# Will this change to a Trainium2 kernel pass its check?

The kernel runs 3 model parts in a row (bitnet, griffin, tinyllama) on the 8 cores of one Trainium2 chip. It is written with Tile and Bass and kept as a source tree under src/, which a build step joins into one file. The check builds it, runs it in the instruction-level simulator with the race detector on, and compares the outputs with a reference. The source before the change passes.

## The change

~~~diff
--- a/src/bitnet/attend.py
+++ b/src/bitnet/attend.py
@@ -3,7 +3,7 @@
 from src.bitnet.rope import rotate, turn_tables, values
 from src.common.arena import narrow
 from src.common.lines import section
-from src.common.softmax import soften
+from src.common.softmax import divide, exps, peaks, soften
 OP = mybir.AluOpType
 SPANS = (0, 128, 384)
 TURNED = (0, 320, 512)
@@ -19,18 +19,20 @@
     n = f.pe.up(inst)
     s.finish(f.pe, n, *halves, m.hT, bank)
     return n
-def score(f, m, s, head, rotated):
+def score(f, m, s, head, rotated=0):
     nc, q = f.nc, (m.q0, m.q1)[head % 2]
-    nc.tensor.wait_ge(f.dve.sem, rotated)
+    if rotated:
+        nc.tensor.wait_ge(f.dve.sem, rotated)
     for (t0, n), out in zip(TILES, score_rows(f, head)):
         keys = t0 + n
         nc.tensor.matmul(out, lhsT=q[:, t0 : t0 + n], rhs=m.k[:, :keys], start=True, stop=False)
         inst = nc.tensor.matmul(out[:, t0:keys], lhsT=f.consts.ident[:n, :n], rhs=f.consts.causal[:n, :n], start=False, stop=True)
     n = f.pe.up(inst)
     s.finish(f.pe, n, q, m.k, f.consts.ident, f.consts.causal, f.banks[2 * (head % 2)], f.banks[2 * (head % 2) + 1])
-def turn(f, m, s, head, soft):
+def turn(f, m, s, head, soft=0):
     nc, p, pT = f.nc, (m.p0, m.p1)[head % 2], (m.pT0, m.pT1)[head % 2]
-    nc.tensor.wait_ge(f.dve.sem, soft)
+    if soft:
+        nc.tensor.wait_ge(f.dve.sem, soft)
     view = narrow(f.banks[6], 576)
     for r, (r0, rn) in enumerate(TILES):
         for t in range(r, 3):
@@ -56,29 +58,44 @@
     nc.vector.wait_ge(f.pe.sem, n)
     n = f.dve.up(nc.vector.tensor_copy(out=out[:], in_=bank[:, :320]))
     s.finish(f.dve, n, out, bank)
+def bufs(m, head):
+    return ((m.swap0, m.t10, m.t20, m.q0), (m.swap1, m.t11, m.t21, m.q1))[head % 2]
+def softmax_of(f, m, head):
+    p, peak, total, inv = ((m.p0, m.peak0, m.sum0, m.inv0), (m.p1, m.peak1, m.sum1, m.inv1))[head % 2]
+    groups = [(n, 0, [(r, p[:n, at : at + r.shape[1]])]) for r, at, (_, n) in zip(score_rows(f, head), SPANS, TILES)]
+    return groups, peak, total, inv, [p, *f.banks[2 * (head % 2) : 2 * (head % 2) + 2]]
 def first(f, m, w, rides):
     with section(f, "bitnet_attend0") as s:
         made = turn_tables(f, m, s)
-        rotate(f, m, s, f.banks[3], m.swap1, m.t11, m.t21, m.k, tables=made, scale=SCALE)
+        free = rotate(f, m, s, f.banks[3], *bufs(m, 1)[:3], m.k, tables=made, scale=SCALE)
         ready = project(f, m, w, s, 0)
-        f.stream.issue(s, rides, after=(f.pe, ready))
+        f.stream.issue(s, rides)
         values(f, m, s)
-        rotated = rotate(f, m, s, f.banks[4], m.swap0, m.t10, m.t20, m.q0, ready=ready)
-        project(f, m, w, s, 1)
+        rotated = rotate(f, m, s, f.banks[4], *bufs(m, 0), ready=ready)
+        ready = project(f, m, w, s, 1)
         score(f, m, s, 0, rotated)
-def step(f, m, w, i, rides):
+        rotate(f, m, s, f.banks[5], *bufs(m, 1), ready=ready, free=free)
+def step(f, m, w, i):
     with section(f, f"bitnet_attend{i}") as s:
-        p, peak, total, inv = ((m.p0, m.peak0, m.sum0, m.inv0), (m.p1, m.peak1, m.sum1, m.inv1))[(i + 1) % 2]
-        if i < 3:
-            project(f, m, w, s, i + 1)
-        f.stream.issue(s, rides)
-        rows = [(n, 0, [(r, p[:n, at : at + r.shape[1]])]) for r, at, (_, n) in zip(score_rows(f, i - 1), SPANS, TILES)]
-        soft = soften(f, s, rows, peak, total, inv, [p, *f.banks[2 * ((i + 1) % 2) : 2 * ((i + 1) % 2) + 2]])
-        if i < 4:
-            bufs = ((m.swap0, m.t10, m.t20, m.q0), (m.swap1, m.t11, m.t21, m.q1))[i % 2]
-            rotated = rotate(f, m, s, f.banks[4 + i % 2], *bufs)
+        ready = project(f, m, w, s, i + 1)
+        soft = soften(f, s, *softmax_of(f, m, i - 1))
         turned = turn(f, m, s, i - 1, soft)
-        if i < 4:
-            score(f, m, s, i, rotated)
+        score(f, m, s, i)
+        rotate(f, m, s, f.banks[4 + (i + 1) % 2], *bufs(m, i + 1), ready=ready)
         mix(f, m, s, i - 1, turned)
+def last_softmaxes(f, m):
+    with section(f, "bitnet_attend3") as s:
+        score(f, m, s, 3)
+        scored = f.pe.at
+        two, three = softmax_of(f, m, 2), softmax_of(f, m, 3)
+        ready2 = peaks(f, s, two[0], two[1])
+        f.nc.vector.wait_ge(f.pe.sem, scored)
+        ready3 = peaks(f, s, three[0], three[1])
+        done2 = exps(f, s, two[0], ready2, two[1], two[2], two[4])
+        done3 = exps(f, s, three[0], ready3, three[1], three[2], three[4])
+        divide(f, s, two[0], done2, two[2], two[3], two[4])
+        divide(f, s, three[0], done3, three[2], three[3], three[4])
+def last_values(f, m, head):
+    with section(f, f"bitnet_attend_mix{head}") as s:
+        mix(f, m, s, head, turn(f, m, s, head))
 
--- a/src/bitnet/gate_up.py
+++ b/src/bitnet/gate_up.py
@@ -15,13 +15,13 @@
     for k in range(count):
         inst = f.nc.tensor.matmul(f.banks[j][:, :320], lhsT=stationary(t, k, j), rhs=z[:, k, :], start=first and k == 0, stop=last and k == count - 1)
     return inst
-def run(f, b, w, own, rides):
+def run(f, b, w, rides):
     nc = f.nc
     with section(f, "bitnet_gate") as s:
         for j in ORDER:
             inst = feed(f, b, w, j, 0, True, False)
             if j == ORDER[0]:
-                landed = f.stream.issue(s, own + rides, after=(f.pe, f.pe.up(inst)))[: len(own)]
+                f.stream.issue(s, rides, after=(f.pe, f.pe.up(inst)))
         c, total = f.consts, f.banks[7]
         parts = [(total[:, :320], c.ones32[:], (0, 320)), (total[:, :160], c.parity[:, 0, :], (320, 160)), (total[:, 160:320], c.parity[:, 1, :], (320, 160))]
         nc.scalar.wait_ge(f.pe.sem, spread(f, parts, b.stats))
@@ -30,9 +30,6 @@
         s.finish(f.pe, f.pe.at, b.stats, c.ones32, c.parity)
         nc.vector.wait_ge(f.act.sem, normed)
         for i, j in enumerate(ORDER):
-            if i < 2:
-                for line, count in landed[i::2]:
-                    nc.tensor.wait_ge(line.sem, count)
             feed(f, b, w, j, 1, False, False)
             ready = f.pe.up(feed(f, b, w, j, 2, False, True))
             if i % 2 or j == 6:
--- a/src/bitnet/lift.py
+++ b/src/bitnet/lift.py
@@ -29,13 +29,15 @@
         scale_tables(f, m)
         s.finish(f.pe, f.pe.at, *x, c.ident, w.wkv0, w.wkv1, f.banks[3], f.banks[6], m.hT)
         s.finish(f.act, f.act.at, m.junk, m.ss, m.rs, c.eps, *x)
-        s.finish(f.dve, f.dve.at, m.hT, m.ss, m.sum0, m.sum1, f.vectors.first_cols, *f.banks[:3])
+        s.finish(f.dve, f.dve.at, m.hT, f.vectors.first_cols, *f.banks[:3])
         s.finish(f.pool, f.pool.at, m.cs, m.css, m.rs)
+def clear(f, m):
+    with section(f, "bitnet_clear") as s:
+        for t in (m.ss, m.sum0, m.sum1):
+            f.dve.up(f.nc.vector.memset(t[:], 1.0))
+        s.finish(f.dve, f.dve.at, m.ss, m.sum0, m.sum1)
 def squares(f, m, x):
     nc = f.nc
-    f.dve.up(nc.vector.memset(m.sum0[:], 1.0))
-    f.dve.up(nc.vector.memset(m.sum1[:], 1.0))
-    nc.scalar.wait_ge(f.dve.sem, f.dve.up(nc.vector.memset(m.ss[:], 1.0)))
     for t, (_, n) in enumerate(TILES):
         if t:
             nc.scalar.wait_ge(f.act.sem, f.act.at)
--- a/src/bitnet/rope.py
+++ b/src/bitnet/rope.py
@@ -14,10 +14,12 @@
     s.finish(f.pe, f.pe.at, m.css, f.consts.ident)
     s.finish(f.act, n, f.banks[0])
     return n
-def rotate(f, m, s, bank, swap, t1, t2, out, ready=0, tables=0, scale=None):
+def rotate(f, m, s, bank, swap, t1, t2, out, ready=0, tables=0, free=0, scale=None):
     nc = f.nc
     if ready:
         nc.scalar.wait_ge(f.pe.sem, ready)
+    if free:
+        nc.scalar.wait_ge(f.dve.sem, free)
     f.act.up(nc.scalar.copy(out=swap[0:64, :], in_=bank[64:128, :320]))
     n = f.act.up(nc.scalar.copy(out=swap[64:128, :], in_=bank[0:64, :320]))
     nc.vector.wait_ge(f.act.sem, max(n, tables))
--- a/src/common/ids.py
+++ b/src/common/ids.py
@@ -1,8 +1,8 @@
 class Ids:
     def __init__(self, nc):
         self.nc, self.kept = nc, {}
-    def read_all(self):
-        for engine in (self.nc.tensor, self.nc.vector, self.nc.scalar):
+    def read(self, *engines):
+        for engine in engines:
             self.pid(engine)
     def pid(self, engine):
         key = str(engine.engine)
--- a/src/common/softmax.py
+++ b/src/common/softmax.py
@@ -1,6 +1,6 @@
 from concourse import mybir
 ACT, OP, X = mybir.ActivationFunctionType, mybir.AluOpType, mybir.AxisListType.X
-def soften(f, s, groups, peak, total, inv, used, part=None):
+def peaks(f, s, groups, peak, part=None):
     nc, ready = f.nc, []
     for i, (n, scored, spans) in enumerate(groups):
         if scored:
@@ -14,24 +14,35 @@
         ready.append(at)
     if part is None:
         ready = [at] * len(groups)
+    return ready
+def exps(f, s, groups, ready, peak, total, used, part=None):
+    nc, done = f.nc, []
     for i, (n, _, spans) in enumerate(groups):
         nc.scalar.wait_ge(f.dve.sem, ready[i])
         for k, (score, p) in enumerate(spans):
             out = total[:n, i : i + 1] if len(spans) == 1 else part[:n, 4 * i + 2 + k : 4 * i + 3 + k]
-            ready[i] = f.act.up(nc.scalar.activation(out=p, in_=score, func=ACT.Exp, bias=peak[:n, i : i + 1], accum_out=out))
+            at = f.act.up(nc.scalar.activation(out=p, in_=score, func=ACT.Exp, bias=peak[:n, i : i + 1], accum_out=out))
+        done.append(at)
+    s.finish(f.act, f.act.at, peak, total if part is None else part, *used)
+    return done
+def divide(f, s, groups, done, total, inv, used, part=None):
+    nc = f.nc
     for i, (n, _, spans) in enumerate(groups):
         if len(spans) > 1:
-            nc.vector.wait_ge(f.act.sem, ready[i])
-            f.dve.up(nc.vector.tensor_reduce(out=total[:n, i : i + 1], in_=part[:n, 4 * i + 2 : 4 * i + 4], axis=X, op=OP.add))
-    nc.vector.wait_ge(f.act.sem, f.act.at)
-    nc.vector.wait_ge(f.dve.sem, f.dve.at)
+            nc.vector.wait_ge(f.act.sem, done[i])
+            at = f.dve.up(nc.vector.tensor_reduce(out=total[:n, i : i + 1], in_=part[:n, 4 * i + 2 : 4 * i + 4], axis=X, op=OP.add))
+    nc.vector.wait_ge(f.act.sem, done[-1])
+    if part is not None:
+        nc.vector.wait_ge(f.dve.sem, at)
     n = f.dve.up(nc.vector.reciprocal(out=inv[:, : len(groups)], in_=total[:, : len(groups)]))
     nc.vector.wait_ge(f.dve.sem, n)
     for i, (n, _, spans) in enumerate(groups):
         for _, p in spans:
             f.dve.up(nc.vector.tensor_scalar(out=p, in0=p, scalar1=inv[:n, i : i + 1], scalar2=None, op0=OP.mult))
-    tensors = [peak, total, *used] + ([part] if part is not None else [])
-    s.finish(f.act, f.act.at, *tensors)
-    s.finish(f.dve, f.dve.at, inv, *tensors)
+    s.finish(f.dve, f.dve.at, total, inv, *used, *([part] if part is not None else []))
     return f.dve.at
+def soften(f, s, groups, peak, total, inv, used, part=None):
+    ready = peaks(f, s, groups, peak, part)
+    done = exps(f, s, groups, ready, peak, total, used, part)
+    return divide(f, s, groups, done, total, inv, used, part)
 
--- a/src/common/stream.py
+++ b/src/common/stream.py
@@ -1,5 +1,5 @@
 from src.common.lines import Line, section
-RING = 4
+RING = 8
 class Stream:
     def __init__(self, f):
         self.f = f
--- /dev/null
+++ b/src/common/tables.py
@@ -0,0 +1,9 @@
+from src.common.lines import section
+LOGS = "natural_log_exp_and_others"
+CURVES = "gelu_apprx_tanh_and_others"
+def load(f, name):
+    f.nc.scalar.preload_act_table_set(name)
+def load_alone(f, name):
+    with section(f, "tables"):
+        load(f, name)
+
--- a/src/griffin/branches.py
+++ b/src/griffin/branches.py
@@ -1,6 +1,7 @@
 from concourse import mybir
 from src.common.lines import section
 from src.common.norm import inverse_root, spread
+from src.common.tables import CURVES, load
 from src.common.vectors import col, cols
 from src.griffin.config import WIDTH
 from src.griffin.feed import feed
@@ -22,6 +23,7 @@
         nc.vector.wait_ge(f.act.sem, normed)
         for i in (0, 1):
             convolve(f, g, s, i, ready[i])
+        load(f, CURVES)
         ready = [f.pe.up(feed(f, outs[2 + i], w.wy1, i, g.xG1, False, True)) for i in (0, 1)]
         s.finish(f.pe, f.pe.at, w.wu0, w.wy0, w.wu1, w.wy1, g.xG0, g.xG1)
         for i in (0, 1):
--- a/src/griffin/gate_up.py
+++ b/src/griffin/gate_up.py
@@ -1,6 +1,7 @@
 from concourse import mybir
 from src.common.lines import section
 from src.common.norm import inverse_root, spread
+from src.common.tables import CURVES, LOGS, load
 from src.griffin.config import WIDTH
 from src.griffin.feed import feed
 ACT, OP = mybir.ActivationFunctionType, mybir.AluOpType
@@ -15,6 +16,7 @@
                 f.stream.issue(s, rides, after=(f.pe, f.pe.up(inst)))
         nc.scalar.wait_ge(f.pe.sem, spread(f, [(outs[7], c.ones32[:], (0, 256))], g.stats))
         normed = inverse_root(f, g.rbc[:], outs[7], WIDTH)
+        load(f, CURVES)
         s.finish(f.pe, f.pe.at, g.stats, c.ones32)
         nc.vector.wait_ge(f.act.sem, normed)
         for n, j in enumerate(ORDER):
@@ -26,6 +28,7 @@
                 leave(f, g, s, n // 2, ready)
         s.finish(f.pe, ready, w.wmg0, w.wmu0, w.wmg1, w.wmu1, g.zG0, g.zG1)
         s.finish(f.act, f.act.at, c.eps)
+        load(f, LOGS)
 def leave(f, g, s, i, ready):
     nc = f.nc
     t, gel, v = ((g.t0, g.gel0, g.v0), (g.t1, g.gel1, g.v1))[i % 2]
--- a/src/griffin/gates.py
+++ b/src/griffin/gates.py
@@ -1,5 +1,6 @@
 from concourse import mybir
 from src.common.lines import section
+from src.common.tables import LOGS, load
 from src.griffin.feed import feed
 ACT, OP = mybir.ActivationFunctionType, mybir.AluOpType
 FLOOR = 2.0**-60
@@ -18,32 +19,35 @@
             nc.scalar.wait_ge(f.pe.sem, ready[j])
             f.act.up(nc.scalar.activation(out=out[:, j % 2, :], in_=f.banks[j][:, :256], func=ACT.Tanh, bias=half[:, j % 2 : j % 2 + 1], scale=0.5))
         s.finish(f.act, f.act.at, g.half_r, g.half_i, *f.banks[:4])
-        opened = f.act.at
-        for i in (0, 1):
-            one(f, g, s, i, opened)
-def one(f, g, s, i, opened):
-    nc = f.nc
-    keep, rest, open_, feed_, trail = (t[:, i, :] for t in (g.keep, g.rest, g.open, g.feed, g.trail))
-    u, m = (g.u0, g.u1)[i], (g.m0, g.m1)[i]
-    soft = g.soft[:, i : i + 1]
+        recur(f, g, s)
+def recur(f, g, s):
+    nc, opened = f.nc, f.act.at
+    load(f, LOGS)
+    us, ms = (g.u0, g.u1), (g.m0, g.m1)
+    keep, rest, gate, feeds, trail = ([t[:, i, :] for i in (0, 1)] for t in (g.keep, g.rest, g.open, g.feed, g.trail))
     nc.scalar.wait_ge(f.act.sem, opened)
-    kept = f.act.up(nc.scalar.activation(out=keep, in_=keep, func=ACT.Exp, scale=soft, bias=soft))
-    nc.vector.wait_ge(f.act.sem, kept)
-    at = f.dve.up(nc.vector.scalar_tensor_tensor(out=rest, in0=keep, scalar=-1.0, in1=keep, op0=OP.mult, op1=OP.mult))
-    nc.vector.wait_ge(f.dve.sem, at)
-    at = f.dve.up(nc.vector.tensor_scalar(out=rest, in0=rest, scalar1=1.0, scalar2=FLOOR, op0=OP.add, op1=OP.max))
-    nc.scalar.wait_ge(f.dve.sem, at)
-    n = f.act.up(nc.scalar.activation(out=rest, in_=rest, func=ACT.Ln))
-    nc.scalar.wait_ge(f.act.sem, n)
-    n = f.act.up(nc.scalar.activation(out=rest, in_=rest, func=ACT.Exp, scale=0.5, bias=f.consts.lnhalf[:]))
-    at = f.dve.up(nc.vector.scalar_tensor_tensor(out=feed_, in0=open_, scalar=1.0, in1=u[:], op0=OP.add, op1=OP.mult))
-    nc.vector.wait_ge(f.act.sem, n)
-    nc.vector.wait_ge(f.dve.sem, at)
-    at = f.dve.up(nc.vector.tensor_tensor(out=feed_, in0=feed_, in1=rest, op=OP.mult))
-    nc.vector.wait_ge(f.dve.sem, at)
-    at = f.dve.up(nc.vector.tensor_tensor_scan(out=trail, data0=keep, data1=feed_, initial=0.0, op0=OP.mult, op1=OP.add))
-    nc.vector.wait_ge(f.dve.sem, at)
-    at = f.dve.up(nc.vector.tensor_tensor(out=m[:], in0=trail, in1=g.side[:, i, :], op=OP.mult))
-    s.finish(f.act, n, g.soft, f.consts.lnhalf)
-    s.finish(f.dve, at, u, m, g.keep, g.rest, g.open, g.feed, g.trail, g.side)
+    kept = [f.act.up(nc.scalar.activation(out=k, in_=k, func=ACT.Exp, scale=g.soft[:, i : i + 1], bias=g.soft[:, i : i + 1])) for i, k in enumerate(keep)]
+    nc.vector.wait_ge(f.act.sem, opened)
+    for i in (0, 1):
+        opened = f.dve.up(nc.vector.scalar_tensor_tensor(out=feeds[i], in0=gate[i], scalar=1.0, in1=us[i][:], op0=OP.add, op1=OP.mult))
+    ready = []
+    for i in (0, 1):
+        nc.vector.wait_ge(f.act.sem, kept[i])
+        at = f.dve.up(nc.vector.scalar_tensor_tensor(out=rest[i], in0=keep[i], scalar=-1.0, in1=keep[i], op0=OP.mult, op1=OP.mult))
+        nc.vector.wait_ge(f.dve.sem, at)
+        at = f.dve.up(nc.vector.tensor_scalar(out=rest[i], in0=rest[i], scalar1=1.0, scalar2=FLOOR, op0=OP.add, op1=OP.max))
+        nc.scalar.wait_ge(f.dve.sem, at)
+        nc.scalar.wait_ge(f.act.sem, f.act.up(nc.scalar.activation(out=rest[i], in_=rest[i], func=ACT.Ln)))
+        ready.append(f.act.up(nc.scalar.activation(out=rest[i], in_=rest[i], func=ACT.Exp, scale=0.5, bias=f.consts.lnhalf[:])))
+    for i in (0, 1):
+        nc.vector.wait_ge(f.act.sem, ready[i])
+        nc.vector.wait_ge(f.dve.sem, opened)
+        at = f.dve.up(nc.vector.tensor_tensor(out=feeds[i], in0=feeds[i], in1=rest[i], op=OP.mult))
+        nc.vector.wait_ge(f.dve.sem, at)
+        at = f.dve.up(nc.vector.tensor_tensor_scan(out=trail[i], data0=keep[i], data1=feeds[i], initial=0.0, op0=OP.mult, op1=OP.add))
+        nc.vector.wait_ge(f.dve.sem, at)
+        at = f.dve.up(nc.vector.tensor_tensor(out=ms[i][:], in0=trail[i], in1=g.side[:, i, :], op=OP.mult))
+        s.finish(f.dve, at, us[i], ms[i])
+    s.finish(f.act, f.act.at, g.soft, f.consts.lnhalf)
+    s.finish(f.dve, at, g.keep, g.rest, g.open, g.feed, g.trail, g.side)
 
--- a/src/schedule.py
+++ b/src/schedule.py
@@ -2,7 +2,7 @@
 from src.bitnet import loads as bitnet_loads
 from src.bitnet.config import SPEC as BITNET_SPEC
 from src.bitnet.plan import BACK, FRONT, WEIGHTS
-from src.common import consts, vectors, warm
+from src.common import consts, tables, vectors, warm
 from src.common.exchange import gather
 from src.common.frame import ORDERED
 from src.griffin import branches, gates, prepare
@@ -37,67 +37,73 @@
         griffin(f, b, g, gw, e, t, tw)
         tinyllama(f, e, t, tw)
 def bitnet(f, m, b, w, g, gw):
-    out, hidden, lower = bitnet_loads.out_weights(f, w), bitnet_loads.gate_weights(f, w), bitnet_loads.down_weights(f, w)
-    f.stream.load("bitnet_tokens", bitnet_loads.tokens(f, m) + [vectors.first_load(f)] + bitnet_loads.tables(f, m), engine=f.nc.scalar)
+    f.stream.load("bitnet_tokens", [vectors.first_load(f)] + bitnet_loads.tokens(f, m))
+    tables.load_alone(f, tables.LOGS)
+    f.stream.load("bitnet_tables", bitnet_loads.tables(f, m), engine=f.nc.scalar)
+    consts.make(f)
+    lift.clear(f, m)
+    f.ids.read(f.nc.tensor, f.nc.vector)
     f.stream.load("bitnet_heads", bitnet_loads.heads(f, w))
-    consts.make(f)
-    f.ids.read_all()
-    warm.wait(f, "start", 16)
     vectors.turn(f, True)
     lift.run(f, m, w)
     mixed = [t[:] for t in (m.mixG0, m.mixG1, m.mixG2, m.mixG3)]
+    mine = (m.mix0, m.mix1, m.mix2, m.mix3)
     with gather(f, mixed) as wire:
-        attend.first(f, m, w, bitnet_loads.own_columns(f, m) + out)
-        rides = ([vectors.rest_load(f)], hidden[:2], [], [])
-        for i in (1, 2, 3, 4):
-            if i == 4:
-                mix_out.early(f, m, w, 0)
-                mix_out.early(f, m, w, 1)
-            attend.step(f, m, w, i, rides[i - 1])
-            wire.send(mixed[i - 1], (m.mix0, m.mix1, m.mix2, m.mix3)[i - 1][:], EACH)
+        attend.first(f, m, w, bitnet_loads.own_columns(f, m) + [vectors.rest_load(f)] + bitnet_loads.out_weights(f, w))
+        f.stream.load("bitnet_hidden", bitnet_loads.gate_weights(f, w))
+        for i in (1, 2):
+            attend.step(f, m, w, i)
+            wire.send(mixed[i - 1], mine[i - 1][:], EACH)
+        down.clear_repeats(f, w)
+        f.stream.load("bitnet_down", bitnet_loads.down_weights(f, w))
+        attend.last_softmaxes(f, m)
+        f.stream.load("griffin_branches", griffin_loads.branches(f, gw))
+        for h in (2, 3):
+            mix_out.early(f, m, w, h - 2)
+            attend.last_values(f, m, h)
+            wire.send(mixed[h], mine[h][:], EACH)
     lift.turn_own(f, m)
     vectors.turn(f, False)
-    down.clear_repeats(f, w)
     with gather(f, [b.zG0[:], b.zG1[:], b.zG2[:], b.stats[:]]) as wire:
         mix_out.early(f, m, w, 2)
         mix_out.last(f, m, b, w)
         for landing, z in ((b.zG0, b.z0), (b.zG1, b.z1), (b.zG2, b.z2)):
             wire.send(landing[:], z[:], EACH)
         wire.send(b.stats[:], b.row[:1, :], ROW)
-    warm.wait(f, "z", 6)
+    warm.wait(f, "z", 4)
     low, high = b.remG[:64, 1:9, :], b.remG[64:, 0:8, :]
     with gather(f, [b.hidG0[:], b.hidG1[:], b.hidG2[:], low, high]) as wire:
-        gate_up.run(f, b, w, hidden[2:], lower + griffin_loads.gate_r(f, gw))
+        gate_up.run(f, b, w, griffin_loads.gate_r(f, gw) + griffin_loads.hidden(f, gw))
         for landing, hid in ((b.hidG0, b.hid0), (b.hidG1, b.hid1), (b.hidG2, b.hid2)):
             wire.send(landing[:], hid[:], EACH)
         wire.send(low, b.rem[:64, :], EACH)
         wire.send(high, b.rem[:64, :], EACH)
     prepare.run(f, g)
-    warm.wait(f, "hid", 8)
+    warm.wait(f, "hid", 10)
     with gather(f, [g.xG0[:], g.xG1[:], g.stats[:]]) as wire:
-        down.run(f, b, w, g, griffin_loads.branches(f, gw) + griffin_loads.gate_i(f, gw))
+        down.run(f, b, w, g, griffin_loads.gate_i(f, gw) + griffin_loads.out(f, gw))
         wire.send(g.xG0[:], g.z0[:], EACH)
         wire.send(g.xG1[:], g.z1[:], EACH)
         wire.send(g.stats[:], g.row[:1, :], ROW)
 def griffin(f, b, g, w, e, t, tw):
-    hidden = griffin_loads.hidden(f, w)
     k, v = tiny_loads.past(f, e)
     warm.wait(f, "x0", 14, bank=6)
     with gather(f, [g.uG0[:], g.uG1[:]]) as wire:
-        branches.run(f, g, w, griffin_loads.out(f, w) + hidden[:1])
+        branches.run(f, g, w, griffin_loads.down(f, w))
         wire.send(g.uG0[:], g.u0[:], EACH)
         wire.send(g.uG1[:], g.u1[:], EACH)
     back = f.place("bitnet_back", hand_back.PLAN)
     hand_back.turn(f, b, back)
     warm.wait(f, "u", 14)
     with gather(f, [g.mG0[:], g.mG1[:]]) as wire:
-        gates.run(f, g, w, hidden[1:2] + [k])
+        gates.run(f, g, w, [k])
         wire.send(g.mG0[:], g.m0[:], EACH)
         wire.send(g.mG1[:], g.m1[:], EACH)
     tiny_prepare.mask(f, e)
-    warm.wait(f, "m", 36)
+    f.ids.read(f.nc.scalar)
+    warm.wait(f, "m", 24)
     with gather(f, [g.zG0[:], g.zG1[:], g.stats[:]]) as wire:
-        griffin_mix_out.run(f, g, w, (b.y0, b.y1), hidden[2:])
+        griffin_mix_out.run(f, g, w, (b.y0, b.y1), [])
         wire.send(g.zG0[:], g.zb0[:], EACH)
         wire.send(g.zG1[:], g.zb1[:], EACH)
         wire.send(g.stats[:], g.row[:1, :], ROW)
@@ -109,7 +115,7 @@
     warm.wait(f, "z1", 18)
     landings = [x[:] for x in (g.hidG0, g.hidG1, g.hidG2, g.hidG3)]
     with gather(f, landings) as wire:
-        griffin_gate_up.run(f, g, w, griffin_loads.down(f, w) + tiny_loads.keys_values(f, tw) + tiny_loads.queries(f, tw))
+        griffin_gate_up.run(f, g, w, [v] + tiny_loads.keys_values(f, tw) + tiny_loads.queries(f, tw))
         for landing, hid in zip(landings, (g.hid0, g.hid1, g.hid2, g.hid3)):
             wire.send(landing, hid[:], EACH)
     hand_back.store(f, own, shared)
@@ -117,7 +123,7 @@
     tiny_prepare.rotation(f, t)
     warm.wait(f, "hid2", 18)
     with gather(f, [t.xG[:], e.stats[:]]) as wire:
-        griffin_down.run(f, g, w, e, [v] + tiny_loads.out(f, tw))
+        griffin_down.run(f, g, w, e, tiny_loads.out(f, tw))
         wire.send(t.xG[:], e.z[:], "R p j t -> S p R j t")
         wire.send(e.stats[:], e.row[:1, :], ROW)
     residual.turn(f, g, e)
~~~

## Review

The change moves waits in softmax, rope and attend, enlarges RING in the stream and moves loads. What does the old attention do line by line, and which waits stood before the reads of the score banks?

~~~text
$ cat -n src/bitnet/attend.py | sed -n '1,80p'
1	from concourse import mybir
2	from src.bitnet.config import SCALE, TILES
3	from src.bitnet.rope import rotate, turn_tables, values
4	from src.common.arena import narrow
5	from src.common.lines import section
6	from src.common.softmax import soften
7	OP = mybir.AluOpType
8	SPANS = (0, 128, 384)
9	TURNED = (0, 320, 512)
10	def score_rows(f, head):
11	    a, b = f.banks[2 * (head % 2)], f.banks[2 * (head % 2) + 1]
12	    return a[:, 0:128], a[:, 128:384], b[:64, 0:320]
13	def project(f, m, w, s, head):
14	    bank, halves = f.banks[4 + head % 2], (w.wq0, w.wq1, w.wq2, w.wq3)[2 * (head // 2) :][:2]
15	    for k in range(20):
16	        t = halves[k // 10]
17	        at = 128 * (head % 2)
18	        inst = f.nc.tensor.matmul(bank[:, :320], lhsT=t[:, k % 10, at : at + 128], rhs=m.hT[:, k, :], start=k == 0, stop=k == 19)
19	    n = f.pe.up(inst)
20	    s.finish(f.pe, n, *halves, m.hT, bank)
21	    return n
22	def score(f, m, s, head, rotated):
23	    nc, q = f.nc, (m.q0, m.q1)[head % 2]
24	    nc.tensor.wait_ge(f.dve.sem, rotated)
25	    for (t0, n), out in zip(TILES, score_rows(f, head)):
26	        keys = t0 + n
27	        nc.tensor.matmul(out, lhsT=q[:, t0 : t0 + n], rhs=m.k[:, :keys], start=True, stop=False)
28	        inst = nc.tensor.matmul(out[:, t0:keys], lhsT=f.consts.ident[:n, :n], rhs=f.consts.causal[:n, :n], start=False, stop=True)
29	    n = f.pe.up(inst)
30	    s.finish(f.pe, n, q, m.k, f.consts.ident, f.consts.causal, f.banks[2 * (head % 2)], f.banks[2 * (head % 2) + 1])
31	def turn(f, m, s, head, soft):
32	    nc, p, pT = f.nc, (m.p0, m.p1)[head % 2], (m.pT0, m.pT1)[head % 2]
33	    nc.tensor.wait_ge(f.dve.sem, soft)
34	    view = narrow(f.banks[6], 576)
35	    for r, (r0, rn) in enumerate(TILES):
36	        for t in range(r, 3):
37	            t0, n = TILES[t]
38	            at = SPANS[t] + r0
39	            out = view[:rn, TURNED[r] + t0 - r0 : TURNED[r] + t0 - r0 + n]
40	            inst = nc.tensor.transpose(out, p[:n, at : at + rn], f.consts.ident[:n, :n])
41	    n = f.pe.up(inst)
42	    s.finish(f.pe, n, p, f.consts.ident)
43	    nc.scalar.wait_ge(f.pe.sem, n)
44	    f.act.up(nc.scalar.copy(out=pT[:, :512], in_=view[:, :512]))
45	    n = f.act.up(nc.scalar.copy(out=pT[:64, 512:576], in_=view[:64, 512:576]))
46	    s.finish(f.act, n, f.banks[6])
47	    return n
48	def mix(f, m, s, head, turned):
49	    nc, pT, bank, out = f.nc, (m.pT0, m.pT1)[head % 2], f.banks[7], (m.mix0, m.mix1, m.mix2, m.mix3)[head]
50	    nc.tensor.wait_ge(f.act.sem, turned)
51	    for r, (r0, rn) in enumerate(TILES):
52	        span = 320 - r0
53	        inst = nc.tensor.matmul(bank[:, r0:320], lhsT=m.v[:rn, r, :], rhs=pT[:rn, TURNED[r] : TURNED[r] + span], start=r == 0, stop=r == 2)
54	    n = f.pe.up(inst)
55	    s.finish(f.pe, n, pT, m.v)
56	    nc.vector.wait_ge(f.pe.sem, n)
57	    n = f.dve.up(nc.vector.tensor_copy(out=out[:], in_=bank[:, :320]))
58	    s.finish(f.dve, n, out, bank)
59	def first(f, m, w, rides):
60	    with section(f, "bitnet_attend0") as s:
61	        made = turn_tables(f, m, s)
62	        rotate(f, m, s, f.banks[3], m.swap1, m.t11, m.t21, m.k, tables=made, scale=SCALE)
63	        ready = project(f, m, w, s, 0)
64	        f.stream.issue(s, rides, after=(f.pe, ready))
65	        values(f, m, s)
66	        rotated = rotate(f, m, s, f.banks[4], m.swap0, m.t10, m.t20, m.q0, ready=ready)
67	        project(f, m, w, s, 1)
68	        score(f, m, s, 0, rotated)
69	def step(f, m, w, i, rides):
70	    with section(f, f"bitnet_attend{i}") as s:
71	        p, peak, total, inv = ((m.p0, m.peak0, m.sum0, m.inv0), (m.p1, m.peak1, m.sum1, m.inv1))[(i + 1) % 2]
72	        if i < 3:
73	            project(f, m, w, s, i + 1)
74	        f.stream.issue(s, rides)
75	        rows = [(n, 0, [(r, p[:n, at : at + r.shape[1]])]) for r, at, (_, n) in zip(score_rows(f, i - 1), SPANS, TILES)]
76	        soft = soften(f, s, rows, peak, total, inv, [p, *f.banks[2 * ((i + 1) % 2) : 2 * ((i + 1) % 2) + 2]])
77	        if i < 4:
78	            bufs = ((m.swap0, m.t10, m.t20, m.q0), (m.swap1, m.t11, m.t21, m.q1))[i % 2]
79	            rotated = rotate(f, m, s, f.banks[4 + i % 2], *bufs)
80	        turned = turn(f, m, s, i - 1, soft)
~~~

What do rotate, turn_tables and values in src/bitnet/rope.py wait for, and which count does rotate return?

~~~text
$ cat -n src/bitnet/rope.py | sed -n '1,49p'
1	from concourse import mybir
2	from src.bitnet.config import TILES
3	from src.common.arena import narrow
4	OP = mybir.AluOpType
5	def turn_tables(f, m, s):
6	    nc = f.nc
7	    view = narrow(f.banks[0], 640).rearrange("p (i t) -> p i t", i=2)
8	    for i in (0, 1):
9	        for t, (t0, n) in enumerate(TILES):
10	            inst = nc.tensor.transpose(view[:, i, t0 : t0 + n], m.css[:n, i, t, :], f.consts.ident[:n, :n])
11	    n = f.pe.up(inst)
12	    nc.scalar.wait_ge(f.pe.sem, n)
13	    n = f.act.up(nc.scalar.copy(out=m.turns[:], in_=view))
14	    s.finish(f.pe, f.pe.at, m.css, f.consts.ident)
15	    s.finish(f.act, n, f.banks[0])
16	    return n
17	def rotate(f, m, s, bank, swap, t1, t2, out, ready=0, tables=0, scale=None):
18	    nc = f.nc
19	    if ready:
20	        nc.scalar.wait_ge(f.pe.sem, ready)
21	    f.act.up(nc.scalar.copy(out=swap[0:64, :], in_=bank[64:128, :320]))
22	    n = f.act.up(nc.scalar.copy(out=swap[64:128, :], in_=bank[0:64, :320]))
23	    nc.vector.wait_ge(f.act.sem, max(n, tables))
24	    cos, sin = m.turns[:, 0, :], m.turns[:, 1, :]
25	    if scale is None:
26	        f.dve.up(nc.vector.tensor_tensor(out=t2[:], in0=swap[:], in1=sin, op=OP.mult))
27	        n = f.dve.up(nc.vector.tensor_tensor(out=t1[:], in0=bank[:, :320], in1=cos, op=OP.mult))
28	    else:
29	        f.dve.up(nc.vector.scalar_tensor_tensor(out=t2[:], in0=swap[:], scalar=scale, in1=sin, op0=OP.mult, op1=OP.mult))
30	        n = f.dve.up(nc.vector.scalar_tensor_tensor(out=t1[:], in0=bank[:, :320], scalar=scale, in1=cos, op0=OP.mult, op1=OP.mult))
31	    s.finish(f.dve, n, bank)
32	    nc.vector.wait_ge(f.dve.sem, n)
33	    n = f.dve.up(nc.vector.tensor_tensor(out=out[:], in0=t1[:], in1=t2[:], op=OP.add))
34	    s.finish(f.dve, n, swap, t1, t2, out, m.turns)
35	    return n
36	def values(f, m, s):
37	    nc = f.nc
38	    view = narrow(f.banks[7], 384).rearrange("p (t e) -> p t e", t=3)
39	    f.act.up(nc.scalar.copy(out=m.vT[:], in_=f.banks[6][:, :320]))
40	    s.finish(f.act, f.act.at, f.banks[6])
41	    nc.tensor.wait_ge(f.act.sem, f.act.at)
42	    for t, (t0, n) in enumerate(TILES):
43	        inst = nc.tensor.transpose(view[:n, t, :], m.vT[:, t0 : t0 + n], f.consts.ident[:])
44	    n = f.pe.up(inst)
45	    s.finish(f.pe, n, m.vT, f.consts.ident)
46	    nc.vector.wait_ge(f.pe.sem, n)
47	    for t, (_, n) in enumerate(TILES):
48	        f.dve.up(nc.vector.tensor_scalar(out=m.v[:n, t, :], in0=view[:n, t, :], scalar1=m.rs[:n, t : t + 1], scalar2=None, op0=OP.mult))
49	    s.finish(f.dve, f.dve.at, m.v, m.rs, f.banks[7])
~~~

How do section, finish and up in src/common/lines.py define the orders between sections and the counts of each engine?

~~~text
$ cat -n src/common/lines.py | sed -n '1,24p'
1	from contextlib import contextmanager
2	class Line:
3	    def __init__(self, tc, name):
4	        self.sem, self.at = tc.alloc_semaphore(name), 0
5	    def up(self, inst, by=1):
6	        inst.then_inc(self.sem, by)
7	        self.at += by
8	        return self.at
9	class Section:
10	    def __init__(self):
11	        self.done = {}
12	    def finish(self, line, value, *tensors):
13	        self.done.setdefault((line.sem, value), []).extend(t[:] for t in tensors)
14	@contextmanager
15	def section(f, name):
16	    lines = f.engines + f.stream.ring
17	    for line in lines:
18	        line.at = 0
19	    s = Section()
20	    with f.tc.tile_critical(name=name, done=s.done):
21	        yield s
22	        for line in lines:
23	            if line.at:
24	                s.done.setdefault((line.sem, line.at), [])
~~~

In what order do the sections, loads and gathers of src/schedule.py stand before the change?

~~~text
$ cat -n src/schedule.py | sed -n '1,80p'
1	from src.bitnet import attend, down, gate_up, hand_back, lift, mix_out
2	from src.bitnet import loads as bitnet_loads
3	from src.bitnet.config import SPEC as BITNET_SPEC
4	from src.bitnet.plan import BACK, FRONT, WEIGHTS
5	from src.common import consts, vectors, warm
6	from src.common.exchange import gather
7	from src.common.frame import ORDERED
8	from src.griffin import branches, gates, prepare
9	from src.griffin import down as griffin_down
10	from src.griffin import gate_up as griffin_gate_up
11	from src.griffin import hand_back as griffin_back
12	from src.griffin import loads as griffin_loads
13	from src.griffin import mix_out as griffin_mix_out
14	from src.griffin.config import SPEC as GRIFFIN_SPEC
15	from src.griffin.plan import PLAN as GRIFFIN
16	from src.griffin.plan import WEIGHTS as GRIFFIN_WEIGHTS
17	from src.tinyllama import attend as tiny_attend
18	from src.tinyllama import loads as tiny_loads
19	from src.tinyllama import mix_out as tiny_mix_out
20	from src.tinyllama import prepare as tiny_prepare
21	from src.tinyllama import qkv, residual
22	from src.tinyllama.config import SPEC as TINYLLAMA_SPEC
23	from src.tinyllama.config import TOKENS as LAST
24	from src.tinyllama.plan import EARLY, LATE
25	from src.tinyllama.plan import WEIGHTS as TINYLLAMA_WEIGHTS
26	SPECS = {**BITNET_SPEC, **GRIFFIN_SPEC, **TINYLLAMA_SPEC}
27	EACH = "R p c -> S p R c"
28	ROW = "R p c -> S (R p) c"
29	WHOLE = "R p t c -> S R p t c"
30	def run(f):
31	    m, b, w = f.place("front", FRONT), f.place("back", BACK), f.place("bitnet_w", WEIGHTS)
32	    g, gw = f.place("griffin", GRIFFIN), f.place("griffin_w", GRIFFIN_WEIGHTS)
33	    e, t, tw = f.place("early", EARLY), f.place("late", LATE), f.place("tinyllama_w", TINYLLAMA_WEIGHTS)
34	    f.vectors = f.place("vector", vectors.PLAN)
35	    with f.tc.manual_schedule(engines=ORDERED):
36	        bitnet(f, m, b, w, g, gw)
37	        griffin(f, b, g, gw, e, t, tw)
38	        tinyllama(f, e, t, tw)
39	def bitnet(f, m, b, w, g, gw):
40	    out, hidden, lower = bitnet_loads.out_weights(f, w), bitnet_loads.gate_weights(f, w), bitnet_loads.down_weights(f, w)
41	    f.stream.load("bitnet_tokens", bitnet_loads.tokens(f, m) + [vectors.first_load(f)] + bitnet_loads.tables(f, m), engine=f.nc.scalar)
42	    f.stream.load("bitnet_heads", bitnet_loads.heads(f, w))
43	    consts.make(f)
44	    f.ids.read_all()
45	    warm.wait(f, "start", 16)
46	    vectors.turn(f, True)
47	    lift.run(f, m, w)
48	    mixed = [t[:] for t in (m.mixG0, m.mixG1, m.mixG2, m.mixG3)]
49	    with gather(f, mixed) as wire:
50	        attend.first(f, m, w, bitnet_loads.own_columns(f, m) + out)
51	        rides = ([vectors.rest_load(f)], hidden[:2], [], [])
52	        for i in (1, 2, 3, 4):
53	            if i == 4:
54	                mix_out.early(f, m, w, 0)
55	                mix_out.early(f, m, w, 1)
56	            attend.step(f, m, w, i, rides[i - 1])
57	            wire.send(mixed[i - 1], (m.mix0, m.mix1, m.mix2, m.mix3)[i - 1][:], EACH)
58	    lift.turn_own(f, m)
59	    vectors.turn(f, False)
60	    down.clear_repeats(f, w)
61	    with gather(f, [b.zG0[:], b.zG1[:], b.zG2[:], b.stats[:]]) as wire:
62	        mix_out.early(f, m, w, 2)
63	        mix_out.last(f, m, b, w)
64	        for landing, z in ((b.zG0, b.z0), (b.zG1, b.z1), (b.zG2, b.z2)):
65	            wire.send(landing[:], z[:], EACH)
66	        wire.send(b.stats[:], b.row[:1, :], ROW)
67	    warm.wait(f, "z", 6)
68	    low, high = b.remG[:64, 1:9, :], b.remG[64:, 0:8, :]
69	    with gather(f, [b.hidG0[:], b.hidG1[:], b.hidG2[:], low, high]) as wire:
70	        gate_up.run(f, b, w, hidden[2:], lower + griffin_loads.gate_r(f, gw))
71	        for landing, hid in ((b.hidG0, b.hid0), (b.hidG1, b.hid1), (b.hidG2, b.hid2)):
72	            wire.send(landing[:], hid[:], EACH)
73	        wire.send(low, b.rem[:64, :], EACH)
74	        wire.send(high, b.rem[:64, :], EACH)
75	    prepare.run(f, g)
76	    warm.wait(f, "hid", 8)
77	    with gather(f, [g.xG0[:], g.xG1[:], g.stats[:]]) as wire:
78	        down.run(f, b, w, g, griffin_loads.branches(f, gw) + griffin_loads.gate_i(f, gw))
79	        wire.send(g.xG0[:], g.z0[:], EACH)
80	        wire.send(g.xG1[:], g.z1[:], EACH)
~~~

Those lines showed that section resets every count and passes done to tile_critical, and the old order. Hazards so far: weight slots shared with attention tiles, sync blocked by an early load, eight ring semaphores, unwritten sum rows, and lost waits in attend. Where does src/bitnet/plan.py place the weights?

~~~text
$ cat -n src/bitnet/plan.py | sed -n '1,70p'
1	from src.common.arena import F32
2	FRONT = {
3	    "x0": ("stem", 0, [128, 2560]),
4	    "x1": ("stem", 5120, [128, 2560]),
5	    "x2": ("stem", 10240, [128, 2560]),
6	    "hT": ("stem", 15360, [128, 20, 320]),
7	    "junk": ("work", 0, [128, 2560]),
8	    "cs": ("work", 5120, [128, 2, 3, 64]),
9	    "css": ("work", 6656, [128, 2, 3, 128]),
10	    "turns": ("work", 8192, [128, 2, 320]),
11	    "ss": ("work", 9472, [128, 4], F32),
12	    "rs": ("work", 9504, [128, 4], F32),
13	    "xo": ("work", 9536, [128, 3, 256]),
14	    "xs": ("work", 11072, [128, 2, 128]),
15	    "xT": ("work", 12736, [128, 800]),
16	    "k": ("pair", 5120, [128, 320]),
17	    "vT": ("pair", 5760, [128, 320]),
18	    "v": ("pair", 6400, [128, 3, 128]),
19	}
20	for _b in (0, 1):
21	    for _i, _n in enumerate(("swap", "t1", "t2", "q")):
22	        FRONT[f"{_n}{_b}"] = ("pair", 2560 * _b + 640 * _i, [128, 320])
23	    FRONT[f"p{_b}"] = ("pair", 7168 + 1408 * _b, [128, 704])
24	    FRONT[f"pT{_b}"] = ("pair", 9984 + 1152 * _b, [128, 576])
25	    FRONT[f"peak{_b}"] = ("pair", 14848 + 96 * _b, [128, 4], F32)
26	    FRONT[f"sum{_b}"] = ("pair", 14880 + 96 * _b, [128, 4], F32)
27	    FRONT[f"inv{_b}"] = ("pair", 14912 + 96 * _b, [128, 4], F32)
28	for _h in range(4):
29	    FRONT[f"mix{_h}"] = ("pair", 12288 + 640 * _h, [128, 320])
30	    FRONT[f"mixG{_h}"] = ("wide", 5120 * _h, [128, 8, 320])
31	BACK = {
32	    "x1": ("work", 0, [128, 800], F32),
33	    "z0": ("work", 3200, [128, 320]),
34	    "z1": ("work", 3840, [128, 320]),
35	    "z2": ("work", 4480, [128, 160]),
36	    "sq": ("work", 4800, [128, 800]),
37	    "rbc": ("work", 6400, [128, 320], F32),
38	    "rem": ("work", 9600, [128, 320]),
39	    "y0": ("work", 10240, [128, 320]),
40	    "y1": ("work", 10880, [128, 320]),
41	    "y2": ("work", 11520, [128, 160]),
42	    "stats": ("last", 16384, [8, 480], F32),
43	    "row": ("last", 18304, [8, 480], F32),
44	    "zG0": ("stem", 0, [128, 8, 320]),
45	    "zG1": ("stem", 5120, [128, 8, 320]),
46	    "zG2": ("stem", 10240, [128, 8, 160]),
47	    "remG": ("wide", 15360, [128, 9, 320]),
48	}
49	for _j in range(3):
50	    BACK[f"hid{_j}"] = ("work", 7680 + 640 * _j, [128, 320])
51	    BACK[f"hidG{_j}"] = ("wide", 5120 * _j, [128, 8, 320])
52	for _b in (0, 1):
53	    for _i, _n in enumerate(("g", "g2", "u")):
54	        BACK[f"{_n}{_b}"] = ("pair", 1280 * (3 * _b + _i), [128, 320], F32)
55	WEIGHTS = {
56	    "wkv0": ("front", 0, [128, 10, 256]),
57	    "wkv1": ("front", 5120, [128, 10, 256]),
58	    "wg0": ("deep", 0, [128, 8, 496]),
59	    "wu0": ("deep", 7936, [128, 8, 368]),
60	    "wg1": ("deep", 13824, [128, 8, 496]),
61	    "wu1": ("deep", 21760, [128, 8, 368]),
62	    "wg2": ("deep", 27648, [128, 4, 496]),
63	    "wu2": ("deep", 31616, [128, 4, 368]),
64	    "wd3": ("tail", 18432, [128, 4, 384]),
65	}
66	for _i in range(4):
67	    WEIGHTS[f"wq{_i}"] = ("front", 10240 + 5120 * _i, [128, 10, 256])
68	    WEIGHTS[f"wo{_i}"] = ("side", 3840 * _i, [128, 5, 384])
69	for _j in range(3):
70	    WEIGHTS[f"wd{_j}"] = ("tail", 6144 * _j, [128, 8, 384])
~~~

Which offsets does src/griffin/plan.py give the griffin tiles and weights that now load earlier?

~~~text
$ cat -n src/griffin/plan.py | sed -n '1,53p'
1	from src.common.arena import F32
2	PLAN = {
3	    "diag": ("fix", 3200, [128, 2, 4, 128]),
4	    "stats": ("last", 20160, [8, 256], F32),
5	    "soft": ("fix", 5248, [128, 2], F32),
6	    "half_r": ("fix", 5280, [128, 2], F32),
7	    "half_i": ("fix", 5312, [128, 2], F32),
8	    "bsum": ("fix", 5344, [128, 2], F32),
9	    "row": ("last", 18240, [8, 256], F32),
10	    "tmp": ("fix", 5376, [128, 2], F32),
11	    "z0": ("work", 4864, [128, 256]),
12	    "z1": ("work", 5376, [128, 256]),
13	    "sq": ("work", 3840, [128, 2, 256]),
14	    "rbc": ("work", 5888, [128, 256], F32),
15	    "p": ("work", 6912, [128, 2, 260]),
16	    "u0": ("work", 7968, [128, 256]),
17	    "u1": ("work", 8480, [128, 256]),
18	    "side": ("work", 8992, [128, 2, 256]),
19	    "m0": ("work", 0, [128, 256]),
20	    "m1": ("work", 512, [128, 256]),
21	    "zb0": ("work", 1024, [128, 256]),
22	    "zb1": ("work", 1536, [128, 256]),
23	    "x1": ("work", 11840, [128, 2, 256], F32),
24	    "branch": ("tail", 15360, [128, 2, 256], F32),
25	    "keep": ("tail", 15360, [128, 2, 256], F32),
26	    "rest": ("tail", 17408, [128, 2, 256], F32),
27	    "open": ("tail", 19456, [128, 2, 256], F32),
28	    "feed": ("wide", 16384, [128, 2, 256], F32),
29	    "trail": ("wide", 18432, [128, 2, 256], F32),
30	    "yy0": ("work", 4864, [128, 256]),
31	    "yy1": ("work", 5376, [128, 256]),
32	}
33	for _j in (0, 1):
34	    PLAN[f"xG{_j}"] = ("pair", 4096 * _j, [128, 8, 256])
35	    PLAN[f"uG{_j}"] = ("pair", 8192 + 4096 * _j, [128, 8, 256])
36	    PLAN[f"mG{_j}"] = ("pair", 4096 * _j, [128, 8, 256])
37	    PLAN[f"zG{_j}"] = ("pair", 8192 + 4096 * _j, [128, 8, 256])
38	    for _i, _n in enumerate(("t", "gel", "v")):
39	        PLAN[f"{_n}{_j}"] = ("tail", 15360 + 1024 * (3 * _j + _i), [128, 256], F32)
40	for _j in range(4):
41	    PLAN[f"hid{_j}"] = ("work", (2048, 2560, 3072, 0)[_j], [128, 256])
42	    PLAN[f"hidG{_j}"] = ("wide", 4096 * _j, [128, 8, 256])
43	WEIGHTS = {
44	    "wu": ("last", 0, 2, 256),
45	    "wy": ("last", 8192, 2, 256),
46	    "wr": ("stem", 19968, 2, 256),
47	    "wi": ("stem", 0, 2, 256),
48	    "wo": ("stem", 8192, 2, 256),
49	    "wmg": ("front", 0, 2, 512),
50	    "wmu": ("front", 16384, 2, 512),
51	    "wmd": ("side", 0, 4, 256),
52	}
53	WEIGHTS = {f"{n}{j}": (zone, at + 16 * cols * j, [128, 8, cols]) for n, (zone, at, count, cols) in WEIGHTS.items() for j in range(count)}
~~~

The section of tables.load_alone, whose done map stays empty, is an added hazard. Which pages in docs/ describe the critical section and its done map?

~~~text
$ grep -rnE 'tile_critical|preload_act_table|act_table|done=' docs
(library or docs, not printed)
~~~

The search pointed to docs/trainium-docs/programming-models/02-tile.md, lines 118 to 160, for sections with done, and to 03-scalar-engine.md line 162 for table sets. What does Tile guarantee for a section with done, an empty map, or a tensor left out of it?

~~~text
$ cat -n docs/trainium-docs/programming-models/02-tile.md | sed -n '116,172p'
(library or docs, not printed)
~~~

02-tile.md says that between the instructions of one section body Tile puts no waits, so the kernel has to order them. The score banks are free once the softmaxes of heads 2 and 3 end, but early(0) of the output matmuls now stands before the values of head 2, and early(1) between those of heads 2 and 3. Which banks does mix_out.early write, and what orders them against turn and mix?

~~~text
$ cat -n src/bitnet/mix_out.py | sed -n '1,39p'
1	from concourse import bass, mybir
2	from src.bitnet.config import GROUPS, HALF
3	from src.common.lines import section
4	from src.common.norm import squares_row
5	from src.common.vectors import col
6	ACT, OP = mybir.ActivationFunctionType, mybir.AluOpType
7	SLOTS = ((0, 320), (320, 320), (640, 160))
8	def outputs(f):
9	    return f.banks[0][:, :320], f.banks[1][:, :320], f.banks[4][:, :160]
10	def moving(f, whole, j):
11	    return whole if j < 2 else whole[:, bass.ds(f.ids.half(f.nc.tensor) * HALF, HALF)]
12	def head(f, m, w, h):
13	    nc, wo, mix = f.nc, (w.wo0, w.wo1, w.wo2, w.wo3)[h], (m.mixG0, m.mixG1, m.mixG2, m.mixG3)[h]
14	    ready = []
15	    for j, out in enumerate(outputs(f)):
16	        for g in range(GROUPS):
17	            inst = nc.tensor.matmul(out, lhsT=wo[:, g, 128 * j : 128 * (j + 1)], rhs=moving(f, mix[:, g, :], j), start=h == 0 and g == 0, stop=h == 3 and g == 4)
18	        ready.append(f.pe.up(inst))
19	    return ready, (wo, mix)
20	def early(f, m, w, h, rides=()):
21	    with section(f, f"bitnet_wo{h}") as s:
22	        ready, used = head(f, m, w, h)
23	        f.stream.issue(s, rides, after=(f.pe, ready[0]))
24	        s.finish(f.pe, f.pe.at, *used, *(f.banks[i] for i in (0, 1, 4)))
25	def last(f, m, b, w):
26	    nc, zs = f.nc, (b.z0, b.z1, b.z2)
27	    with section(f, "bitnet_wo3") as s:
28	        ready, used = head(f, m, w, 3)
29	        s.finish(f.pe, f.pe.at, *used)
30	        for j, (out, (at, n)) in enumerate(zip(outputs(f), SLOTS)):
31	            nc.vector.wait_ge(f.pe.sem, ready[j])
32	            f.dve.up(nc.vector.tensor_tensor(out=b.x1[:, at : at + n], in0=out, in1=m.xT[:, at : at + n], op=OP.add))
33	            nc.scalar.wait_ge(f.dve.sem, f.dve.at)
34	            n = f.act.up(nc.scalar.activation(out=zs[j][:], in_=b.x1[:, at : at + n], func=ACT.Copy, scale=col(f, "bitnet_g_m", j)))
35	            s.finish(f.act, n, zs[j])
36	        s.finish(f.dve, f.dve.at, m.xT, b.x1, *(f.banks[i] for i in (0, 1, 4)))
37	        groups = [[(0, b.sq[:, 0:320], b.x1[:, 0:320]), (0, b.sq[:, 320:640], b.x1[:, 320:640])], [(320, b.sq[:, 640:800], b.x1[:, 640:800])]]
38	        squares_row(f, s, groups, b.row, 480, f.banks[2], [b.sq, b.x1])
39	        s.finish(f.act, f.act.at, f.vectors.cols)
~~~

The table sets loaded by hand are open: nothing read so far says how the build treats a preload beside its own table loads. Which lines in the library handle a preload and the choice of set?

~~~text
$ grep -rnE 'preload_act_table_set|[Pp]reload.*(table|set)|a run picked for' lib/concourse
(library or docs, not printed)
~~~

Line 162 of 03-scalar-engine.md says that an ACTIVATE for which the loaded table set has no entry gives a wrong result and raises no fault. What does lib/concourse/act_sets.py say the build inserts around a table set loaded by hand?

~~~text
$ cat -n lib/concourse/act_sets.py | sed -n '20,90p'
(library or docs, not printed)
~~~

act_sets.py says that in a Bass kernel the build adds a load wherever the set sure to be loaded at that point lacks what an instruction calls for. The other open pair is the down section, which now loads griffin out weights over stem 8192, and clear_repeats, which runs before the down load as it did before the change. Which tiles does src/bitnet/down.py read, and which engine clears the repeats?

~~~text
$ cat -n src/bitnet/down.py | sed -n '1,42p'
1	from concourse import mybir
2	from src.bitnet.config import REPEATS
3	from src.bitnet.mix_out import SLOTS, moving
4	from src.common.lines import section
5	from src.common.norm import squares_row
6	from src.common.vectors import col
7	ACT, OP = mybir.ActivationFunctionType, mybir.AluOpType
8	def clear_repeats(f, w):
9	    with section(f, "bitnet_repeats") as s:
10	        s.finish(f.pool, f.pool.up(f.nc.gpsimd.memset(w.wd2[:REPEATS], 0.0)), w.wd2)
11	def outputs(f):
12	    return f.banks[0][:, :320], f.banks[3][:, :320], f.banks[1][:, :160]
13	def feed(f, b, w, j, out, pieces, first, last):
14	    pairs = []
15	    for i in pieces:
16	        t = (w.wd0, w.wd1, w.wd2, w.wd3)[i]
17	        for k in range(8 if i < 3 else 4):
18	            x = (b.hidG0, b.hidG1, b.hidG2)[i][:, k, :] if i < 3 else b.remG[:, 2 * k + 1, :]
19	            pairs.append((t[:, k, 128 * j : 128 * (j + 1)], moving(f, x, j)))
20	    for i, (lhsT, x) in enumerate(pairs):
21	        inst = f.nc.tensor.matmul(out, lhsT=lhsT, rhs=x, start=first and i == 0, stop=last and i == len(pairs) - 1)
22	    return inst
23	def run(f, b, w, g, rides):
24	    nc, ys, zs = f.nc, (b.y0, b.y1, b.y2), (g.z0, g.z1)
25	    with section(f, "bitnet_down") as s:
26	        for i in (0, 1):
27	            for j, out in enumerate(outputs(f)):
28	                inst = feed(f, b, w, j, out, (i,), i == 0, False)
29	                if i == j == 0:
30	                    f.stream.issue(s, rides, after=(f.pe, f.pe.up(inst)))
31	        ready = [f.pe.up(feed(f, b, w, j, out, (2, 3), False, True)) for j, out in enumerate(outputs(f))]
32	        s.finish(f.pe, f.pe.at, w.wd0, w.wd1, w.wd2, w.wd3, b.hidG0, b.hidG1, b.hidG2, b.remG)
33	        for j, (out, (at, n)) in enumerate(zip(outputs(f), SLOTS)):
34	            nc.vector.wait_ge(f.pe.sem, ready[j])
35	            at = f.dve.up(nc.vector.tensor_tensor(out=ys[j][:], in0=out, in1=b.x1[:, at : at + n], op=OP.add))
36	            s.finish(f.dve, at, ys[j], b.x1, f.banks[(0, 3, 1)[j]])
37	            if j < 2:
38	                nc.scalar.wait_ge(f.dve.sem, at)
39	                at = f.act.up(nc.scalar.activation(out=zs[j][:], in_=ys[j][:, :256], func=ACT.Copy, scale=col(f, "griffin_g_a", j)))
40	                s.finish(f.act, at, zs[j])
41	        squares_row(f, s, [[(0, g.sq[:, 0, :], b.y0[:, :256]), (0, g.sq[:, 1, :], b.y1[:, :256])]], g.row, 256, f.banks[2], [g.sq])
42	        s.finish(f.act, f.act.at, b.y0, b.y1, f.vectors.cols)
~~~

bitnet/down.py reads wd, hidG, remG and x1, none in stem, and GpSimd clears wd2. The unread griffin bodies and the library's treatment of the empty section map are still open. Does the changed kernel pass?

## Verdict

1. The change pipelines attention by one head, splits soften, loads weights earlier, preloads tables and uses eight ring lines.
2. Lost waits in score and turn: where a wait is gone, q, p and k come from an earlier section, and 02-tile.md says that, with done=, code behind a section that depends on its use of a tile it lists gets a wait for the listed value; rotate, exps and divide list them. Inside attend0, free guards swap1; inside attend3, scored guards banks 2 and 3.
3. Banks: project and the rotate of the queries alternate 4 and 5, the rotate of k reads 3, scores alternate 0/1 and 2/3, turn uses 6, mix 7. mix_out.early writes 0, 1 and 4 after attend3 has read the scores.
4. Softmax: done[-1] follows every exp of its own softmax on the scalar engine, and at follows the last sum. The memsets of ss, sum0 and sum1 stand in bitnet_clear, ahead of lift, so partial rows stay written.
5. Gates: vector waits on opened, kept[i] and ready[i] cover gate, keep and rest; no circular wait.
6. Memory: hidden is in front, wo in stem, wmd in side, branches in last 0 to 16384; bitnet_down reads no stem tile.
7. Sync: the GpSimd memset of wd2 needs no later load, and no cycle was found.
8. By act_sets.py, in a Bass kernel, a function that the set sure to be loaded lacks gets a load.
9. Open, weighed as small: the empty done map, semaphore supply, and the unread griffin branches, gate_up and mix_out bodies. Likely it passes.

Forecast: passes.

## The check

~~~text
tile_stack_bitnet_griffin_tinyllama.py: 44 modules, 1643 lines
Relative error of output 0 in the simulator: 6.139e-03
Relative error of output 1 in the simulator: 7.780e-03
Relative error of output 2 in the simulator: 7.723e-03
1 passed
~~~

## What the pass rests on

The check passed, with relative errors up to 7.780e-03, so the open points did not fire. The changed section bitnet_attend3 scores head 3 and reads the scores in one body, between whose instructions Tile adds no waits. Which lines of the changed src/bitnet/attend.py stand between the score matmuls and the vector reads?

~~~text
$ cat -n src/bitnet/attend.py | sed -n '60,101p'
60	    s.finish(f.dve, n, out, bank)
61	def bufs(m, head):
62	    return ((m.swap0, m.t10, m.t20, m.q0), (m.swap1, m.t11, m.t21, m.q1))[head % 2]
63	def softmax_of(f, m, head):
64	    p, peak, total, inv = ((m.p0, m.peak0, m.sum0, m.inv0), (m.p1, m.peak1, m.sum1, m.inv1))[head % 2]
65	    groups = [(n, 0, [(r, p[:n, at : at + r.shape[1]])]) for r, at, (_, n) in zip(score_rows(f, head), SPANS, TILES)]
66	    return groups, peak, total, inv, [p, *f.banks[2 * (head % 2) : 2 * (head % 2) + 2]]
67	def first(f, m, w, rides):
68	    with section(f, "bitnet_attend0") as s:
69	        made = turn_tables(f, m, s)
70	        free = rotate(f, m, s, f.banks[3], *bufs(m, 1)[:3], m.k, tables=made, scale=SCALE)
71	        ready = project(f, m, w, s, 0)
72	        f.stream.issue(s, rides)
73	        values(f, m, s)
74	        rotated = rotate(f, m, s, f.banks[4], *bufs(m, 0), ready=ready)
75	        ready = project(f, m, w, s, 1)
76	        score(f, m, s, 0, rotated)
77	        rotate(f, m, s, f.banks[5], *bufs(m, 1), ready=ready, free=free)
78	def step(f, m, w, i):
79	    with section(f, f"bitnet_attend{i}") as s:
80	        ready = project(f, m, w, s, i + 1)
81	        soft = soften(f, s, *softmax_of(f, m, i - 1))
82	        turned = turn(f, m, s, i - 1, soft)
83	        score(f, m, s, i)
84	        rotate(f, m, s, f.banks[4 + (i + 1) % 2], *bufs(m, i + 1), ready=ready)
85	        mix(f, m, s, i - 1, turned)
86	def last_softmaxes(f, m):
87	    with section(f, "bitnet_attend3") as s:
88	        score(f, m, s, 3)
89	        scored = f.pe.at
90	        two, three = softmax_of(f, m, 2), softmax_of(f, m, 3)
91	        ready2 = peaks(f, s, two[0], two[1])
92	        f.nc.vector.wait_ge(f.pe.sem, scored)
93	        ready3 = peaks(f, s, three[0], three[1])
94	        done2 = exps(f, s, two[0], ready2, two[1], two[2], two[4])
95	        done3 = exps(f, s, three[0], ready3, three[1], three[2], three[4])
96	        divide(f, s, two[0], done2, two[2], two[3], two[4])
97	        divide(f, s, three[0], done3, three[2], three[3], three[4])
98	def last_values(f, m, head):
99	    with section(f, f"bitnet_attend_mix{head}") as s:
100	        mix(f, m, s, head, turn(f, m, s, head))
~~~

Lines 88 to 93 show score of head 3, then the maxima of head 2, then the wait on scored at line 92, then the maxima of head 3 in the same body. Line 65 passes 0 as the scored entry of each group, so peaks adds no wait. Does the kernel still pass when line 92 is gone?

Line 92 of src/bitnet/attend.py makes the vector engine wait until the tensor engine has finished the scores of head 3 in banks 2 and 3. Earlier steps took their scores from a previous section, where Tile adds the wait; in bitnet_attend3 both stand in one body, and the groups carry 0 as their scored entry. Without it the reductions of peaks for head 3 can read the banks while the matmuls write them, so the race detector should report a race there.

~~~diff
--- a/src/bitnet/attend.py
+++ b/src/bitnet/attend.py
@@ -89,7 +89,6 @@
         scored = f.pe.at
         two, three = softmax_of(f, m, 2), softmax_of(f, m, 3)
         ready2 = peaks(f, s, two[0], two[1])
-        f.nc.vector.wait_ge(f.pe.sem, scored)
         ready3 = peaks(f, s, three[0], three[1])
         done2 = exps(f, s, two[0], ready2, two[1], two[2], two[4])
         done3 = exps(f, s, three[0], ready3, three[1], three[2], three[4])
~~~

Likely a data race: RaceCondition in the simulated run on bank2 or bank3, between a matmul from score at line 31 or nearby and the tensor_reduce of peaks in src/common/softmax.py, inside bitnet_attend3.

~~~text
tile_stack_bitnet_griffin_tinyllama.py: 44 modules, 1642 lines
E   concourse.bass_interp.WorkerRaceCondition: Worker process crashed during simulation: 1 (exit code 1), 2 (exit code 1), 3 (exit code 1), 4 (exit code 1), 5 (exit code 1), 6 (exit code 1), 7 (exit code 1), 8 (exit code 1)
E   Worker 1 raised bass_rust.PsumBankConflict: PSUM bank conflict (core 0): DVE READ(bank2) and the earlier PE WRITE(bank2) both use PSUM bank 2, partitions 0-31, and nothing orders them: the earlier instruction is PE instruction #230 and engine DVE is only synchronized with PE instructions through #226. Two engines may not access one 2048-byte PSUM bank within the same 32-partition quadrant at the same time, reads included and whether or not their bytes overlap (here partitions 0-127 on PE and 0-127 on DVE): the bank is one single-ported RAM per partition and the hardware does not arbitrate. On trn2 the NEFF runs to completion and NRT reports TRAINIUM_NC_ERROR_TYPE_PSUM_COLLISION (NRT_EXEC_COMPLETED_WITH_ERR, code 1004), a colliding read can return corrupted data and a colliding Activation or DVE write is mostly dropped; measured for every pairing of a PE write, an Activation read or write and a DVE read or write in one block, clean across quadrants and across banks. Order the two with a semaphore wait, or put them on different banks. (neuron-cc's scheduler fences such pairs, in a 
E   Prior Instruction I-882 :  PE Matmult out=[dt.float32@bank2_set+256:[[512, 128], [1, 128]]] in=[dt.bfloat16@timed_kernel/const_causal_314_set:[[128, 128], [1, 128]], dt.bfloat16@timed_kernel/const_ident_312_set:[[128, 128], [1, 128]]] start_tensor_calc=False stop_tensor_calc=True tile_size=(128, 128) tile_position=(0, 0)  layer=timed_kernel
E   Current Instruction I-888 : DVE TensorReduce wait:S[act]>=23 out=[dt.float32@timed_kernel/front_peak1_125_set:[[4, 128], [1, 1]]] in=[dt.float32@bank2_set:[[512, 128], [1, 128]]] op=AluOpType.max axis=AxisListType.X negate=True  update:S[dve]++1 layer=timed_kernel
E   Prior WRITE AP: PhysicalAccessPattern(ap=[[512, 128], [1, 128]], offset=256, dtype=dt.float32, dynamic_ap_info=None, memref='bank2', memsetref='bank2_set', shape_register=None, bass_ap=None)
E   Current READ AP: PhysicalAccessPattern(ap=[[512, 128], [1, 128]], offset=0, dtype=dt.float32, dynamic_ap_info=None, memref='bank2', memsetref='bank2_set', shape_register=None, bass_ap=None)
E   Prior Instruction Traceback:
E     File "test_sim_stack_bitnet_griffin_tinyllama.py", line 1161, in test_tile_stack_bitnet_griffin_tinyllama
E       _rtest()
E     File "test_sim_stack_bitnet_griffin_tinyllama.py", line 867, in test_tile_stack_bitnet_griffin_tinyllama
E       _ret = tile_stack_bitnet_griffin_tinyllama_kernel(tc, ins, outs)
E     File "src/main.py:8, in tile_stack_bitnet_griffin_tinyllama_kernel
E       schedule__run(common_frame__Frame(tc, ins, outs, stack))
E     File "src/schedule.py:36, in schedule__run
E       schedule__bitnet(f, m, b, w, g, gw)
E     File "src/schedule.py:59, in schedule__bitnet
E       bitnet_attend__last_softmaxes(f, m)
E     File "src/bitnet/attend.py:88, in bitnet_attend__last_softmaxes
E       bitnet_attend__score(f, m, s, 3)
E     File "src/bitnet/attend.py:29, in bitnet_attend__score
E       inst = nc.tensor.matmul(out[:, t0:keys], lhsT=f.consts.ident[:n, :n], rhs=f.consts.causal[:n, :n], start=False, stop=True)
E   Current Instruction Traceback:
E     File "test_sim_stack_bitnet_griffin_tinyllama.py", line 1161, in test_tile_stack_bitnet_griffin_tinyllama
E       _rtest()
E     File "test_sim_stack_bitnet_griffin_tinyllama.py", line 867, in test_tile_stack_bitnet_griffin_tinyllama
E       _ret = tile_stack_bitnet_griffin_tinyllama_kernel(tc, ins, outs)
E     File "src/main.py:8, in tile_stack_bitnet_griffin_tinyllama_kernel
E       schedule__run(common_frame__Frame(tc, ins, outs, stack))
E     File "src/schedule.py:36, in schedule__run
E       schedule__bitnet(f, m, b, w, g, gw)
E     File "src/schedule.py:59, in schedule__bitnet
E       bitnet_attend__last_softmaxes(f, m)
E     File "src/bitnet/attend.py:92, in bitnet_attend__last_softmaxes
E       ready3 = common_softmax__peaks(f, s, three[0], three[1])
E     File "src/common/softmax.py:10, in common_softmax__peaks
E       at = f.dve.up(nc.vector.tensor_reduce(out=out, in_=score, axis=common_softmax__X, op=common_softmax__OP.max, negate=len(spans) == 1))
E   (The other workers' errors are in this exception's `raised`, and on stderr.)
1 failed
~~~

## Why

In src/bitnet/attend.py, section bitnet_attend3 holds both the score matmuls of head 3 and the vector maxima over banks 2 and 3. By 02-tile.md, Tile puts no waits between the instructions of one section body. The groups carry 0 as scored, so line 92 is the wait on f.pe.sem that orders the two. Without it the run ended in PsumBankConflict on bank2. The reported write and read lie at offsets 256 and 0 of one bank. The runs do not isolate the change's other waits, loads or placements. In these runs, vector maxima over a score bank held where a section boundary with the bank listed in finish, or a wait in the body, stood between matmuls and maxima, and failed where neither did.

Read before the verdict: src/bitnet/attend.py:1-80, src/bitnet/rope.py:1-49, src/common/lines.py:1-24, src/schedule.py:1-80, src/bitnet/plan.py:1-70, src/griffin/plan.py:1-53, docs/trainium-docs/programming-models/02-tile.md:116-172, src/bitnet/mix_out.py:1-39, lib/concourse/act_sets.py:20-90, src/bitnet/down.py:1-42.
